# Will this change to a Trainium2 kernel pass its check?

The kernel runs 3 model parts in a row (unet, rnnt, qwen05) on the 8 cores of one Trainium2 chip. It is written with Tile and Bass and kept as a source tree under src/, which a build step joins into one file. The check builds it, runs it in the instruction-level simulator with the race detector on, and compares the outputs with a reference. The source before the change passes.

## The change

~~~diff
--- a/src/windows.py
+++ b/src/windows.py
@@ -1,6 +1,6 @@
 WINDOWS = {
-    "start": "c1_0 c1_1 c1_2",
-    "norm1": "c2_0 c2_1 c2_2",
+    "start": "",
+    "norm1": "c1_0 c1_1 c1_2 c2_0 c2_1 c2_2",
     "norm2": "unet_k unet_v unet_q",
     "norm3": "unet_o rnnt_in/0",
     "values": "rnnt_in/1 rnnt_in/2 rnnt_in/3 rnnt_back rnnt_o rnnt_mup rnnt_mdown qwen_k0 qwen_v0 qwen_q0 qwen_o0 qwen_gate0 qwen_up0",
~~~

## Review

The change moves the names c1_0, c1_1 and c1_2 from the window "start" to the window "norm1" in src/windows.py and leaves "start" empty. Which lines of src/ read WINDOWS, and which files name those windows or the c1 weights?

~~~text
$ grep -rnE 'WINDOWS|windows|c1_[0-9]|"start"|"norm1"|c1_|window\(' src
src/qwen/config.py:3:RUN, WINDOWS, HALVES = 16, 4, 2
src/qwen/config.py:4:EACH = WINDOWS // HALVES
src/qwen/layer.py:20:        k.stream.window(f"keys{l}{h}", first)
src/qwen/layer.py:27:        self.k.stream.window(f"units{l}{h}", first)
src/qwen/layer.py:29:        self.k.stream.window(f"down{l}{h}", first)
src/qwen/attention.py:4:from src.qwen.config import EACH, GROUPS, OWN, PER, ROWS, RUN, TILES, WINDOWS
src/qwen/attention.py:22:            s_ps = k.ps("qs_ps", [ROWS, WINDOWS, CORES, RUN], bank=4 + g)
src/qwen/attention.py:28:            p = k.sb(f"qp{g}", [ROWS, WINDOWS * P], BF16)
src/qwen/attention.py:30:            pt = k.sb(f"qpt{g}", [P, WINDOWS, ROWS], BF16)
src/qwen/attention.py:31:            turn(k, p, w + 1, k.ps("qpt_ps", [P, WINDOWS, ROWS], bank=6, dtype=BF16), pt, nc.scalar.copy)
src/qwen/load.py:7:from src.qwen.config import CH, GROUPS, LAYERS, NEVER, PER, RUN, SCALE, TILES, WINDOWS
src/qwen/load.py:22:    rows = k.sb("trig_rows", [WINDOWS * RUN, 2, 4, 32], BF16)
src/qwen/load.py:24:            for n, name in enumerate(("cos", "sin")) for i in range(WINDOWS)]
src/qwen/load.py:27:    nc, own = k.nc, WINDOWS * RUN
src/windows.py:1:WINDOWS = {
src/windows.py:2:    "start": "c1_0 c1_1 c1_2",
src/windows.py:3:    "norm1": "c2_0 c2_1 c2_2",
src/schedule.py:9:from src.windows import WINDOWS
src/schedule.py:13:    k.stream = Stream(k, unet_loads(k.ins) + rnnt_loads(k.ins) + qwen_loads(k.ins), WINDOWS)
src/common/stream.py:26:    def __init__(self, k, loads, windows):
src/common/stream.py:28:        self.loads, self.windows = {load.name: load for load in loads}, dict(windows)
src/common/stream.py:30:    def window(self, name, gate=None):
src/common/stream.py:31:        for item in self.windows.pop(name, "").split():
src/unet/layer.py:15:        k.stream.window("start")
src/unet/attention.py:22:            k.stream.window("values", first)
src/unet/qkv.py:12:    k.stream.window("norm3", first)
src/unet/resnet.py:40:    k.stream.window("norm1", first)
src/unet/resnet.py:54:    k.stream.window("norm2", first)
~~~

The grep showed that src/schedule.py line 13 hands WINDOWS to Stream in src/common/stream.py, whose window method at line 30 pops a name and splits its items. What does Stream do with each item and with the gate, and how is a load obtained by its reader?

~~~text
$ cat -n src/common/stream.py | sed -n '1,80p'
1	from src.common.arena import RING, lay
2	from src.common.order import behind
3	from src.common.shapes import BF16, P
4	SEMS = 12
5	def wide(n, tiles):
6	    return n * tiles * 2
7	FIRST = [(f"{c}_{tap}", wide(640, 5)) for c in ("c1", "c2") for tap in range(3)] + [("unet_" + n, wide(640, 5)) for n in "kvqo"]
8	FIRST += [("rnnt_in", wide(2560, 5)), ("rnnt_back", wide(2560, 5)), ("rnnt_o", wide(640, 5)), ("rnnt_mup", wide(1280, 5)), ("rnnt_mdown", wide(640, 10))]
9	FIRST += [(f"qwen_{n}{l}", wide(128, 7)) for l in range(2) for n in "kv"]
10	SECOND = [(f"qwen_{n}{l}", wide(c, t)) for l in range(2) for n, c, t in (("q", 896, 7), ("o", 896, 7), ("gate", 608, 7), ("up", 608, 7), ("down", 896, 5))]
11	PLACES = lay(*RING, FIRST) | lay(*RING, SECOND)
12	class Load:
13	    def __init__(self, name, tiles, n, pieces):
14	        self.name, self.tiles, self.n, self.pieces = name, tiles, n, pieces
15	def matrix(name, w, blocks=1):
16	    (rows, n), pieces = w.shape, []
17	    full, rest = divmod(rows, P)
18	    src = w[: full * P, :].rearrange("(t p) n -> p t n", p=P)
19	    for b in range(blocks):
20	        cols = slice(b * n // blocks, (b + 1) * n // blocks)
21	        pieces.append(((slice(0, P), slice(0, full), cols), src[:, :, cols]))
22	    if rest:
23	        pieces.append(((slice(0, rest), slice(full, full + 1), slice(0, n)), w[full * P :, :].rearrange("(t p) n -> p t n", t=1)))
24	    return Load(name, full + (rest > 0), n, pieces)
25	class Stream:
26	    def __init__(self, k, loads, windows):
27	        self.k, self.tiles, self.count = k, {}, 0
28	        self.loads, self.windows = {load.name: load for load in loads}, dict(windows)
29	        self.sems = [k.tc.alloc_semaphore(f"stream_{n}") for n in range(SEMS)]
30	    def window(self, name, gate=None):
31	        for item in self.windows.pop(name, "").split():
32	            load, _, piece = item.partition("/")
33	            for n in [int(piece)] if piece else range(len(self.loads[load].pieces)):
34	                self._send(self.loads[load], n, gate)
35	    def _send(self, load, n, gate):
36	        k, tc, (index, src) = self.k, self.k.tc, load.pieces[n]
37	        if load.name not in self.tiles:
38	            self.tiles[load.name] = k.sb("w_" + load.name, [P, load.tiles, load.n], BF16, at=PLACES[load.name])
39	        w, sem = self.tiles[load.name], self.sems[self.count % SEMS]
40	        self.count += 1
41	        with tc.tile_critical(name=f"load_{load.name}_{n}", done={(sem, 16): [w]}):
42	            behind(k, tc.active_crit_inst, gate)
43	            k.nc.sync.dma_start(out=w[index], in_=src).then_inc(sem, 16)
44	    def __getitem__(self, name):
45	        return self.tiles[name]
~~~

The grep also placed the calls for "norm1" and "norm2" at lines 40 and 54 of src/unet/resnet.py. Where, relative to the first convolution and its weight reads, does the call at line 40 stand, and where does its gate, named first, come from?

~~~text
$ cat -n src/unet/resnet.py | sed -n '1,80p'
1	from src.common.groupnorm import group_scale, share_sums
2	from src.common.matmul import accumulate
3	from src.common.order import queued
4	from src.common.shapes import ACT, ALU, AX, BF16, F32, P
5	from src.common.warm import warm
6	from src.unet.config import COUNT, EPS, MID, OWN, RUNS, TILES, WIDE
7	WARM = 9
8	def runs(view):
9	    return view.rearrange("p (i q) -> p i q", i=RUNS)
10	def turned_rows(k, x_rows):
11	    nc, ps = k.nc, k.ps("x_ps", [P, TILES, 128], bank=6, dtype=BF16)
12	    for j in range(TILES):
13	        nc.tensor.transpose(ps[:, j, :WIDE], x_rows[:, j * P : (j + 1) * P], k.consts.ident[:WIDE, :WIDE])
14	    xT, sums, sq = k.sb("xT", [P, TILES, WIDE], BF16), k.sb("gn_sums", [P, 2, TILES], F32), k.sb("gn_sq", [P, OWN], F32)
15	    nc.vector.tensor_copy(xT[:], ps[:, :, :WIDE])
16	    inner = xT[:].rearrange("p t (i q) -> p t i q", i=RUNS)[:, :, :, 2:18]
17	    for j in range(TILES):
18	        last = nc.scalar.activation(out=runs(sq[:]), in_=inner[:, j], func=ACT.Square, accum_out=sums[:, 1, j : j + 1])
19	    nc.vector.tensor_reduce(out=sums[:, 0, :], in_=inner, axis=AX.XY, op=ALU.add)
20	    return xT, sums, last
21	def silu(k, name, x, a, b, cols, edges):
22	    h = k.sb(name, [P, TILES, cols], BF16)
23	    n = (cols // RUNS - 16) // 2
24	    for j in range(TILES):
25	        k.nc.scalar.activation(out=h[:, j, :], in_=x[:, j, :], func=ACT.Silu, scale=a[:, j : j + 1], bias=b[:, j : j + 1])
26	        for side, part in ((0, h[:, j, :n]), (1, h[:, j, cols - n :])):
27	            k.nc.vector.tensor_scalar(out=part, in0=part, scalar1=edges[:, side : side + 1], scalar2=None, op0=ALU.mult)
28	    return h
29	def conv(k, name, h, width, m, ready):
30	    ps = k.ps("conv_ps", [P, RUNS * (width - 2)], bank=m)
31	    pairs = [(k.stream[f"{name}_{tap}"][:, t, m * P : (m + 1) * P], runs(h[:, t, :])[:, :, tap : tap + width - 2])
32	             for t in range(TILES) for tap in range(3)]
33	    queued(k, accumulate(k.nc, runs(ps[:]), pairs).ins, ready)
34	    return runs(ps[:])
35	def first_half(k, xT, every, vec, groups, edges):
36	    nc = k.nc
37	    bias, sq = k.sb("cbias", [P, TILES], F32), k.sb("gn_sq", [P, OWN], F32)
38	    nc.vector.tensor_tensor(out=bias[:], in0=vec["b_c1c"], in1=vec["time"], op=ALU.add)
39	    a, b, first, last = group_scale(k, every, groups, vec["g_r1"], vec["b_r1"], COUNT, EPS, bank=7)
40	    k.stream.window("norm1", first)
41	    ready = warm(k, WARM, last)
42	    h = silu(k, "h1", xT, a, b, WIDE, edges)
43	    y, sums = k.sb("y1", [P, TILES, MID], F32), k.sb("gn_sums", [P, 2, TILES], F32)
44	    for m in range(TILES):
45	        ps, out = conv(k, "c1", h, 20, m, ready), runs(y[:, m, :])
46	        nc.scalar.activation(out=out[:, :, 1:17], in_=ps[:, :, 1:17], func=ACT.Identity, bias=bias[:, m : m + 1], accum_out=sums[:, 0, m : m + 1])
47	        nc.vector.scalar_tensor_tensor(out=runs(sq[:]), in0=out[:, :, 1:17], scalar=1.0, in1=out[:, :, 1:17], op0=ALU.mult, op1=ALU.mult,
48	                                       accum_out=sums[:, 1, m : m + 1])
49	        nc.scalar.activation(out=out[:, :, 0:18:17], in_=ps[:, :, 0:18:17], func=ACT.Identity, bias=bias[:, m : m + 1])
50	    return y, sums
51	def second_half(k, xT, y, every, vec, groups, edges):
52	    nc, sq = k.nc, k.sb("gn_sq", [P, OWN], F32)
53	    a, b, first, last = group_scale(k, every, groups, vec["g_r2"], vec["b_r2"], COUNT, EPS, bank=7)
54	    k.stream.window("norm2", first)
55	    ready = warm(k, WARM, last)
56	    h = silu(k, "h2", y, a, b, MID, edges)
57	    x2, sums = k.sb("x2", [P, TILES, OWN], F32), k.sb("gn_sums", [P, 2, TILES], F32)
58	    for m in range(TILES):
59	        ps = conv(k, "c2", h, 18, m, ready)
60	        nc.vector.scalar_tensor_tensor(out=runs(x2[:, m, :]), in0=ps, scalar=vec["b_c2c"][:, m : m + 1], in1=runs(xT[:, m, :])[:, :, 2:18],
61	                                       op0=ALU.add, op1=ALU.add, accum_out=sums[:, 0, m : m + 1])
62	        nc.scalar.activation(out=sq[:], in_=x2[:, m, :], func=ACT.Square, accum_out=sums[:, 1, m : m + 1])
63	    return x2, sums
~~~

The grep placed the call for "start" at line 15 of src/unet/layer.py, without a gate. What stands before and after that call in the order of the layer?

~~~text
$ cat -n src/unet/layer.py | sed -n '1,60p'
1	from src.common.consts import load_table
2	from src.common.groupnorm import group_matrix, share_sums
3	from src.common.shapes import ACT
4	from src.common.vectors import columns
5	from src.unet import load
6	from src.unet.attention import attention
7	from src.unet.config import GROUPS, GSIZE, TILES
8	from src.unet.output import finish
9	from src.unet.qkv import normed, qkv
10	from src.unet.resnet import first_half, second_half, turned_rows
11	class Unet:
12	    def __init__(self, k, pid):
13	        self.k, self.x_rows = k, load.own_rows(k, pid)
14	        load_table(k, ACT.Silu)
15	        k.stream.window("start")
16	        self.edges = load.edges(k, pid)
17	    def begin(self):
18	        self.xT, sums, last = turned_rows(self.k, self.x_rows)
19	        self.vec_rows = load.vectors(self.k, last)
20	        self.every, self.sent = share_sums(self.k, sums)
21	    def prepare(self):
22	        self.groups = group_matrix(self.k, TILES, GROUPS, GSIZE)
23	        self.vec = columns(self.k, "unet_vec", self.vec_rows, bank=7)
24	    def first(self):
25	        self.y, sums = first_half(self.k, self.xT, self.every, self.vec, self.groups, self.edges)
26	        self.every, self.sent = share_sums(self.k, sums)
27	    def run(self):
28	        k, vec, groups = self.k, self.vec, self.groups
29	        x2, sums = second_half(k, self.xT, self.y, self.every, vec, groups, self.edges)
30	        h, ready = normed(k, x2, share_sums(k, sums)[0], vec, groups)
31	        q, k_all, v_all = qkv(k, h, ready, vec)
32	        return finish(k, x2, attention(k, q, k_all, v_all, vec), vec)
~~~

The stream lines show that _send (lines 35 to 43) allocates the tile at PLACES, takes sems[count % 12] and issues a DMA on nc.sync behind gate. Line 40 of src/unet/resnet.py puts the send before the conv readers at lines 31 and 45. Which gate mechanism does behind add?

~~~text
$ cat -n src/common/order.py | sed -n '1,60p'
1	from concourse import mybir
2	SYNC = mybir.DependencyInfo(mybir.DependencyClass.Sync, mybir.DependencyReason.DATA)
3	QUEUE = mybir.DependencyInfo(mybir.DependencyClass.NoSync, mybir.DependencyReason.SCHED_ONLY)
4	def behind(k, ins, other):
5	    if other is not None:
6	        k.tc.add_manual_dep(ins, other.ins.name, SYNC, reason="held back")
7	def queued(k, ins, other):
8	    if other is not None:
9	        k.tc.add_manual_dep(ins, other.ins.name, QUEUE, reason="queued")
~~~

Line 13 of src/schedule.py builds the Stream, and Unet is split into begin, prepare, first and run. In which order does src/schedule.py interleave these with the other models?

~~~text
$ cat -n src/schedule.py | sed -n '1,60p'
1	from src.common.consts import Consts
2	from src.common.stream import Stream
3	from src.qwen.layer import Qwen
4	from src.qwen.load import loads as qwen_loads
5	from src.rnnt.layer import Rnnt
6	from src.rnnt.load import loads as rnnt_loads
7	from src.unet.layer import Unet
8	from src.unet.load import loads as unet_loads
9	from src.windows import WINDOWS
10	A, B = 0, 1
11	def run(k):
12	    pid = k.nc.partition_id()
13	    k.stream = Stream(k, unet_loads(k.ins) + rnnt_loads(k.ins) + qwen_loads(k.ins), WINDOWS)
14	    k.consts = Consts(k)
15	    unet, rnnt, qwen = Unet(k, pid), Rnnt(k, pid), Qwen(k, pid)
16	    unet.begin()
17	    with k.tc.issue_after(unet.sent.ins):
18	        unet.prepare()
19	    unet.first()
20	    with k.tc.issue_after(unet.sent.ins):
21	        rnnt.prepare()
22	        qwen.prepare()
23	    y0, rows0 = unet.run()
24	    rnnt.begin(y0)
25	    rnnt.step(0)
26	    rows0.send()
27	    rnnt.step(1)
28	    qwen.begin(A, rnnt.finish(A))
29	    rnnt.step(2)
30	    rnnt.step(3)
31	    sent_a = qwen.attend(0, A)
32	    qwen.begin(B, rnnt.finish(B))
33	    sent_b = qwen.attend(0, B)
34	    qwen.feed(0, A, sent_a)
35	    sent_a = qwen.attend(1, A)
36	    qwen.feed(0, B, sent_b)
37	    for rows in rnnt.rows:
38	        rows.send()
39	    sent_b = qwen.attend(1, B)
40	    qwen.feed(1, A, sent_a)
41	    qwen.end(A)
42	    for rows in (rows0, *rnnt.rows):
43	        rows.store(k.nc.scalar, qwen.last_act)
44	    qwen.feed(1, B, sent_b)
45	    qwen.end(B)
~~~

PLACES in src/common/stream.py line 11 comes from lay(*RING, FIRST) joined with lay(*RING, SECOND). Where do the bytes of RING lie, and which other named places in src/common/arena.py may share bytes with c1_0, c1_1 and c1_2?

~~~text
$ cat -n src/common/arena.py | sed -n '1,80p'
1	from src.common.shapes import F32, P, nbytes
2	RING = 0, 154368
3	KEEP = 154368, 158528
4	ACTS = 158528, 212480
5	BANK = 2048
6	def lay(start, end, items):
7	    out, at = {}, start
8	    for name, size in items:
9	        out[name], at = at, at + (size + 31) // 32 * 32
10	    assert at <= end, f"plan needs {at - end} bytes more"
11	    return out
12	class Arena:
13	    def __init__(self, sbuf, psum, plan):
14	        self.sbuf, self.psum, self.plan = sbuf, psum, plan
15	    def sb(self, name, shape, dtype=F32, at=None):
16	        at = self.plan[name] if at is None else at
17	        return self.sbuf.tile(list(shape), dtype, name=name, tag=name, offset=at)
18	    def ps(self, name, shape, bank, dtype=F32):
19	        cols = 1
20	        for n in shape[1:]:
21	            cols *= n
22	        assert shape[0] <= P and bank * BANK + cols * nbytes(dtype) <= 8 * BANK, name
23	        return self.psum.tile(list(shape), dtype, name=name, tag=f"{name}{bank}", offset=bank * BANK)
~~~

The line 39 of src/unet/resnet.py takes first and last from group_scale in src/common/groupnorm.py. Which engine runs the instruction named first, and what does it wait for, so that a DMA ordered behind it may become late or circular?

~~~text
$ cat -n src/common/groupnorm.py | sed -n '1,80p'
1	from src.common.exchange import gather
2	from src.common.norm import rsqrt
3	from src.common.shapes import ALU, AX, BF16, CORES, F32, P
4	def group_matrix(k, tiles, groups, size):
5	    nc, width = k.nc, tiles * P
6	    member = k.sb("member", [groups, width], BF16)
7	    nc.gpsimd.memset(member[:], 1.0)
8	    for sign, base in ((1, 0), (-1, size - 1)):
9	        nc.gpsimd.affine_select(out=member[:], in_=member[:], pattern=[[sign, width]], compare_op=ALU.is_ge, fill=0.0,
10	                                base=base, channel_multiplier=-sign * size)
11	    out = k.sb("groups", [P, tiles, 3, P], BF16)
12	    for j in range(tiles):
13	        lo, hi = max(j - 1, 0), min(j + 2, tiles)
14	        ps = k.ps("groups_ps", [P, 3, P], bank=j % 4)
15	        part = ps[:, lo - j + 1 : hi - j + 1, :]
16	        nc.tensor.matmul(part, lhsT=member[:, j * P : (j + 1) * P], rhs=member[:, lo * P : hi * P], start=True, stop=True)
17	        nc.vector.tensor_copy(out[:, j, lo - j + 1 : hi - j + 1, :], part)
18	    return out
19	def share_sums(k, sums):
20	    nc, tiles = k.nc, sums.shape[2]
21	    own = k.sb("gn_own", [P, 2, 2, tiles], BF16)
22	    nc.vector.tensor_copy(own[:, 0], sums[:])
23	    last = nc.vector.tensor_tensor(out=own[:, 1], in0=sums[:], in1=own[:, 0], op=ALU.subtract)
24	    every = k.sb("gn_all", [P, CORES, 4 * tiles], BF16)
25	    gather(k, every[:], own[:].rearrange("p h s t -> p (h s t)"), "R p f -> S p R f")
26	    return every[:].rearrange("p r (h s t) -> p r h s t", h=2, s=2), last
27	def group_scale(k, every, groups, gain, bias, count, eps, bank):
28	    nc, tiles = k.nc, every.shape[4]
29	    ps = k.ps("gn_ps", [P, tiles, CORES, 2, 2], bank=bank)
30	    first = None
31	    for j in range(tiles):
32	        near = [i for i in (j - 1, j, j + 1) if 0 <= i < tiles]
33	        for i in near:
34	            mm = nc.tensor.matmul(ps[:, j], lhsT=groups[:, i, j - i + 1, :], rhs=every[:, :, :, :, i], start=i == near[0], stop=i == near[-1])
35	            first = first or mm
36	    tot = k.sb("gn_tot", [P, 2, tiles], F32)
37	    nc.vector.tensor_reduce(out=tot[:].rearrange("p s t -> p t s"), in_=ps[:].rearrange("p t r h s -> p t s (r h)"), axis=AX.X, op=ALU.add)
38	    s1, s2 = tot[:, 0], tot[:, 1]
39	    a, b, t = (k.sb(n, [P, tiles], F32) for n in ("gn_a", "gn_b", "gn_t"))
40	    nc.vector.scalar_tensor_tensor(out=b[:], in0=s1, scalar=-1.0 / count**2, in1=s1, op0=ALU.mult, op1=ALU.mult)
41	    nc.vector.scalar_tensor_tensor(out=b[:], in0=s2, scalar=1.0 / count, in1=b[:], op0=ALU.mult, op1=ALU.add)
42	    nc.vector.tensor_scalar(out=b[:], in0=b[:], scalar1=0.0, scalar2=eps, op0=ALU.max, op1=ALU.add)
43	    rsqrt(nc, a[:], b[:], t[:])
44	    nc.vector.tensor_tensor(out=a[:], in0=a[:], in1=gain, op=ALU.mult)
45	    nc.vector.scalar_tensor_tensor(out=b[:], in0=s1, scalar=-1.0 / count, in1=a[:], op0=ALU.mult, op1=ALU.mult)
46	    nc.vector.tensor_tensor(out=b[:], in0=b[:], in1=bias, op=ALU.add)
47	    return a, b, first, mm
~~~

The order lines show a dependency of class Sync for behind and one of class NoSync with the reason SCHED_ONLY for queued; group_scale shows first is the tensor matmul on every. The lines of stream.py show the c1 loads on nc.sync with an ungated start before the change. Which other instructions of src/ run on the sync queue, and which semaphores exist?

~~~text
$ grep -rnE 'nc\.sync|\.sync\b|then_inc|wait_ge|alloc_semaphore|sem_clear|dma_start|behind\(|queued\(' src
src/qwen/rows.py:15:    rows.store(k.nc.sync)
src/qwen/load.py:20:    return load_rows(k, "qwen_vec", rows, [k.nc.sync])
src/qwen/load.py:25:    return batch(k, "trig_rows", rows, dmas, [k.nc.sync])
src/qwen/load.py:39:    return batch(k, "qwen_mask", rows, [(rows[:], dram[bass.ds(pid * RUN, RUN), :])], [k.nc.sync])
src/common/warm.py:11:        queued(k, mm.ins, after)
src/common/output.py:20:        dma = engine.dma_start(out=out, in_=self.every[:, :, :, :])
src/common/output.py:21:        queued(self.k, dma.ins, after)
src/common/stream.py:29:        self.sems = [k.tc.alloc_semaphore(f"stream_{n}") for n in range(SEMS)]
src/common/stream.py:42:            behind(k, tc.active_crit_inst, gate)
src/common/stream.py:43:            k.nc.sync.dma_start(out=w[index], in_=src).then_inc(sem, 16)
src/common/batch.py:3:    sem = k.tc.alloc_semaphore(name)
src/common/batch.py:5:        queued(k, k.tc.active_crit_inst, after)
src/common/batch.py:7:            engines[n % len(engines)].dma_start(out=dst, in_=src).then_inc(sem, 16)
src/common/order.py:4:def behind(k, ins, other):
src/common/order.py:7:def queued(k, ins, other):
src/rnnt/load.py:11:    return load_rows(k, "rnnt_vec", [(key, rows_of(k.ins["rnnt_" + key][:])) for key in VECTORS], [k.nc.sync])
src/rnnt/load.py:14:    return batch(k, "b_in", out, [(out[:], rows_of(k.ins["rnnt_b_in"][:]))], [k.nc.sync])
src/rnnt/load.py:18:    return batch(k, "hc_rows", out, dmas, [k.nc.sync])
src/unet/load.py:19:    return batch(k, "x_rows", out, [(out[to : to + n, :], x[bass.ds(start, n), :]) for to, start, n in pieces], [k.nc.scalar, k.nc.sync])
src/unet/load.py:25:    return batch(k, "edges", out, [(out[:], dram[bass.ds(pid, 1), :, :].rearrange("o p c -> (o p) c"))], [k.nc.sync])
src/unet/qkv.py:23:        queued(k, project(k.nc, ps[:], k.stream["unet_k"], m, h).ins, ready)
src/unet/resnet.py:33:    queued(k, accumulate(k.nc, runs(ps[:]), pairs).ins, ready)
~~~

Line 15 of src/unet/layer.py sits between own_rows and edges, both from src/unet/load.py. How many pieces has each of the c1 loads, and which queues and gates do own_rows, edges and vectors use?

~~~text
$ cat -n src/unet/load.py | sed -n '1,60p'
1	import numpy as np
2	from concourse import bass
3	from src.common.batch import batch
4	from src.common.shapes import BF16, F32, P
5	from src.common.stream import matrix
6	from src.common.vectors import load_rows, rows_of
7	from src.unet.config import CH, ROWS, RUN, RUNS, VECTORS, WIDE
8	def loads(ins):
9	    return [matrix(f"{c}_{tap}", ins[f"unet_w_{c}"][tap]) for c in ("c1", "c2") for tap in range(3)] + [
10	        matrix(f"unet_{name}", ins[f"unet_w_{name}"][:, :]) for name in "kvqo"]
11	def vectors(k, after):
12	    rows = [(key, rows_of(k.ins["unet_" + key][0, :] if key == "time" else k.ins["unet_" + key][:])) for key in VECTORS]
13	    return load_rows(k, "unet_vec", rows, [k.nc.scalar], after)
14	def own_rows(k, pid):
15	    x, out = k.ins["unet_x"], k.sb("x_rows", [WIDE, CH], BF16)
16	    at = pid * RUN
17	    pieces = [(20 * i, at + (P * i - 2), 20) for i in range(1, RUNS - 1)]
18	    pieces += [(0, (at + (ROWS - 2)) % ROWS, 2), (2, at, 18), (100, at + (P * 5 - 2), 18), (118, (at + (P * 5 + RUN)) % ROWS, 2)]
19	    return batch(k, "x_rows", out, [(out[to : to + n, :], x[bass.ds(start, n), :]) for to, start, n in pieces], [k.nc.scalar, k.nc.sync])
20	def edges(k, pid):
21	    table = np.ones((8, P, 2), np.float32)
22	    table[0, :, 0] = table[7, :, 1] = 0.0
23	    dram = k.nc.inline_tensor(table, name="unet_edges")
24	    out = k.sb("edges", [P, 2], F32)
25	    return batch(k, "edges", out, [(out[:], dram[bass.ds(pid, 1), :, :].rearrange("o p c -> (o p) c"))], [k.nc.sync])
~~~

The Unet constructor was shown to issue edges on sync. Line 15 of src/schedule.py constructs Rnnt and Qwen right after Unet. Which loads do their constructors issue on the sync queue, and are these ahead of or behind the gated window?

~~~text
$ grep -rnE 'load\.|def (__init__|prepare|begin)|load_rows|columns\(' src
src/qwen/layer.py:8:    def __init__(self, k, pid):
src/qwen/layer.py:9:        self.k, self.x, self.tables = k, [None] * HALVES, load.Tables(k, pid)
src/qwen/layer.py:11:    def prepare(self):
src/qwen/layer.py:14:    def begin(self, h, y1):
src/qwen/load.py:6:from src.common.vectors import columns, load_rows, rows_of
src/qwen/load.py:20:    return load_rows(k, "qwen_vec", rows, [k.nc.sync])
src/qwen/load.py:55:    def __init__(self, k, pid):
src/qwen/load.py:57:    def prepare(self, k):
src/qwen/load.py:58:        self.vec, self.trig, self.rot = columns(k, "qwen_vec", self.vec_rows, bank=7), trig(k, self.trig_rows), rotation(k)
src/common/output.py:5:    def __init__(self, k, n, part, own, ch):
src/common/arena.py:13:    def __init__(self, sbuf, psum, plan):
src/common/stream.py:13:    def __init__(self, name, tiles, n, pieces):
src/common/stream.py:26:    def __init__(self, k, loads, windows):
src/common/stream.py:28:        self.loads, self.windows = {load.name: load for load in loads}, dict(windows)
src/common/stream.py:36:        k, tc, (index, src) = self.k, self.k.tc, load.pieces[n]
src/common/stream.py:37:        if load.name not in self.tiles:
src/common/stream.py:38:            self.tiles[load.name] = k.sb("w_" + load.name, [P, load.tiles, load.n], BF16, at=PLACES[load.name])
src/common/stream.py:39:        w, sem = self.tiles[load.name], self.sems[self.count % SEMS]
src/common/stream.py:41:        with tc.tile_critical(name=f"load_{load.name}_{n}", done={(sem, 16): [w]}):
src/common/consts.py:6:    def __init__(self, k):
src/common/vectors.py:5:def load_rows(k, name, rows, engines, after=None):
src/common/vectors.py:17:def columns(k, name, loaded, bank):
src/common/kernel.py:2:    def __init__(self, tc, ins, outs, arena):
src/rnnt/layer.py:8:    def __init__(self, k, pid):
src/rnnt/layer.py:9:        self.k, self.rows, self.vec_rows, self.b_in, self.first = k, [], load.vectors(k), load.gate_bias(k), load.first_state(k, pid)
src/rnnt/layer.py:10:    def prepare(self):
src/rnnt/layer.py:11:        self.vec = columns(self.k, "rnnt_vec", self.vec_rows, bank=7)
src/rnnt/layer.py:13:    def begin(self, y0):
src/rnnt/load.py:5:from src.common.vectors import load_rows, rows_of
src/rnnt/load.py:11:    return load_rows(k, "rnnt_vec", [(key, rows_of(k.ins["rnnt_" + key][:])) for key in VECTORS], [k.nc.sync])
src/unet/layer.py:12:    def __init__(self, k, pid):
src/unet/layer.py:13:        self.k, self.x_rows = k, load.own_rows(k, pid)
src/unet/layer.py:16:        self.edges = load.edges(k, pid)
src/unet/layer.py:17:    def begin(self):
src/unet/layer.py:19:        self.vec_rows = load.vectors(self.k, last)
src/unet/layer.py:21:    def prepare(self):
src/unet/layer.py:23:        self.vec = columns(self.k, "unet_vec", self.vec_rows, bank=7)
src/unet/load.py:6:from src.common.vectors import load_rows, rows_of
src/unet/load.py:13:    return load_rows(k, "unet_vec", rows, [k.nc.scalar], after)
src/build.py:44:    def __init__(self, name):
~~~

The lines show every stream send keeps its position in the count (c1 0 to 2, c2 3 to 5, likely), one piece per c1 or c2 load if its rows divide by 128. The unet/load.py lines 8 to 10 build c1 loads by matrix over the rows of unet_w_c1. What sizes CH, TILES and the rest does src/unet/config.py set, so that the rest in matrix is zero?

~~~text
$ grep -rnE = src/unet/config.py
1:ROWS, CH, TILES = 768, 640, 5
2:GROUPS, GSIZE, EPS = 32, 20, 1e-6
3:HEADS, RUNS, RUN = 10, 6, 16
4:WIDE, MID, OWN = RUNS * 20, RUNS * 18, RUNS * 16
5:SCALE = 0.125
6:COUNT = ROWS * GSIZE
7:VECTORS = ("g_r1", "b_r1", "b_c1c", "time", "g_r2", "b_r2", "b_c2c", "g_at", "b_at", "b_q", "b_k", "b_v", "b_o")
8:CHUNKS = (0, 2), (2, 5)
~~~

The hazards named are the memory of c1, its reads, the shared counts and the sync queue. Does the changed kernel pass the check?

## Verdict

1. The change sends c1_0 to c1_2 at src/unet/resnet.py line 40, on sync, behind the first matmul of group_scale, instead of ungated at src/unet/layer.py line 15.
2. Reads: conv lines 31 and 45 look the tiles up after line 40, so the names exist. The done clause of stream.py line 41 ties each section's 16 to its tile.
3. Memory: each c1 tile takes 640*5*2 = 6400 bytes, so the three lie at 0 to 19200, below KEEP and ACTS. The SECOND places overlap them from 0, but qwen_q0 is sent in window "values", after the convolutions in trace order.
4. Counts: 640 rows are five full tiles, one piece each. The sends stay 0 to 2 and then 3 to 5 of twelve semaphores. The thirteenth send is still in "values". batch allocates its own semaphores.
5. Queue: the gate, first, precedes warm and the convolution in the trace and reads no c1 byte. The edges, rnnt and qwen constructor loads are traced ahead of it. c2 already had this gate, so no new cycle was found.
6. The heaviest risk is the scheduler's order on sync and tensor, likely only slower.

Forecast: passes.

## The check

~~~text
tile_stack_unet_rnnt_qwen05.py: 40 modules, 1057 lines
Relative error of output 0 in the simulator: 2.689e-03
Relative error of output 1 in the simulator: 3.582e-03
Relative error of output 2 in the simulator: 4.074e-03
1 passed
~~~

## What the pass rests on

The changed kernel passed, so the memory, counts and queue stayed safe; its safety appears to rest most on the wait for 16 from stream.py line 41, since the convolution reads the bytes that these loads write. Which lines of lib/concourse say how values in a done clause are checked?

~~~text
$ grep -rnE 'done=|done value|listed value' lib/concourse
(library or docs, not printed)
~~~

The remaining doubt is whether a weaker value than 16 in stream.py line 41 leaves a real gap. Which lines of docs say whether a DMA raises its semaphore by 16 at once or in steps of one as its parts end?

~~~text
$ grep -rnE 'then_inc\([a-z_]+, 16\)|16 (DMA )?(engines|queues|rings)|increments? .*by 16|multiple of 16|sixteen' docs
(library or docs, not printed)
~~~

The earlier search did not show how done values are checked; 05-dma-engines.md lines 150 to 152 say of a HWDGE transfer with then_inc(sem, 16) on k engines that its semaphore is first raised by 16 − k and then by one per engine, and that a count below 16 leaves open which bytes are there; with two transfers in flight on one semaphore, even a full count for the first can be reached too early. Which lines of lib/concourse describe how the race detector treats a wait below the full 16?

~~~text
$ grep -rnE 'SemaphoreRace|RaceCondition|partial(ly)? (land|count|wait)|not a multiple of' lib/concourse
(library or docs, not printed)
~~~

The stub of tile_critical holds no rule for done values, and by 02-tile.md line 161 a compile ends where Tile is able to count that a section's body falls short of adding its largest listed value. Which lines of docs say what the race detector reports for a wait that a partial DMA count can meet?

~~~text
$ grep -rnE 'SemaphoreRace|RaceCondition|race detector|semaphore race' docs
(library or docs, not printed)
~~~

The second grep did not show the report for a partial DMA count; the first pointed to lib/concourse/race_detector.pyi, line 141, on completion that descriptors do not prove. What does that stub say a wait on a partial count raises, a RaceCondition or a SemaphoreRace?

~~~text
$ cat -n lib/concourse/race_detector.pyi | sed -n '100,175p'
(library or docs, not printed)
~~~

The stub lines 125 to 143 did not say what a wait on a partial count raises. This patch takes away just the full count for the c1 loads. Does a wait for 1 instead of 16 leave the convolution racing with the load?

The listed value 16 in the done clause at src/common/stream.py line 41 makes the first convolution wait until the c1 loads have landed whole. Since the change they start behind the first group_scale matmul; this wait carries the order, as it did before the change. With the c1 tiles listed at 1 instead, the tensor engine may pass at the first of the counts, before a load has landed whole, and its conv matmuls should read w_c1_0 while the DMA still writes it, which the race detector should report.

~~~diff
--- a/src/common/stream.py
+++ b/src/common/stream.py
@@ -38,7 +38,8 @@
             self.tiles[load.name] = k.sb("w_" + load.name, [P, load.tiles, load.n], BF16, at=PLACES[load.name])
         w, sem = self.tiles[load.name], self.sems[self.count % SEMS]
         self.count += 1
-        with tc.tile_critical(name=f"load_{load.name}_{n}", done={(sem, 16): [w]}):
+        landed = 1 if load.name.startswith("c1_") else 16
+        with tc.tile_critical(name=f"load_{load.name}_{n}", done={(sem, 16): []} | {(sem, landed): [w]}):
             behind(k, tc.active_crit_inst, gate)
             k.nc.sync.dma_start(out=w[index], in_=src).then_inc(sem, 16)
     def __getitem__(self, name):
~~~

Data race: the build should succeed, and the simulator likely stops with a RaceCondition between the sync DMA that writes w_c1_0 and the first convolution matmul on the tensor engine.

~~~text
tile_stack_unet_rnnt_qwen05.py: 40 modules, 1058 lines
E   concourse.bass_interp.WorkerRaceCondition: Worker process crashed during simulation: 1 (exit code 1), 2 (exit code 1), 3 (exit code 1), 4 (exit code 1), 5 (exit code 1), 6 (exit code 1), 7 (exit code 1)
E   Worker 1 raised bass_rust.SemaphoreRace: PE (I-5006) waits for semaphore $101 stream_0 >= 1, which can be met part-way through SP (I-292) (incremented it to 16): on hardware the wait may pass before all of it has landed.
E   (The other workers' errors are in this exception's `raised`, and on stderr.)
1 failed
~~~

## Why

In the changed kernel, src/unet/resnet.py line 40 sends c1_0 to c1_2 on the sync queue behind the first group_scale matmul, traced ahead of the convolution's look-up. Line 41 of src/common/stream.py lists each tile at 16 on its stream semaphore. With only the c1 tiles listed at 1, the run failed: PE waited for stream_0 >= 1, which SP's increment to 16 could meet part-way. That bears out the full count; the runs do not isolate the gate or the places in RING.

The forecast for that patch slipped at the kind of report: it named a data race on w_c1_0, and worker 1 raised a SemaphoreRace on the wait.

With the c1 tiles listed at 16 the kernel passed at either place of the sends; with them listed at 1 at the later place it failed.

Read before the verdict: src/common/stream.py:1-80, src/unet/resnet.py:1-80, src/unet/layer.py:1-60, src/common/order.py:1-60, src/schedule.py:1-60, src/common/arena.py:1-80, src/common/groupnorm.py:1-80, src/unet/load.py:1-60.
